# Will this change to a Trainium2 kernel pass its check?

The kernel runs 4 model parts in a row (aimv2, gmlpb, mamba370, rnnt) on the 8 cores of one Trainium2 chip. It is written with Tile and Bass and kept as a source tree under src/, which a build step joins into one file. The check builds it, runs it in the instruction-level simulator with the race detector on, and compares the outputs with a reference. The source before the change passes.

## The change

~~~diff
--- a/src/aimv2/dense.py
+++ b/src/aimv2/dense.py
@@ -74,10 +74,9 @@
         gelued = k.act.n
         for _ in range(2):
             turned = turn.copy(nc.vector, k.dve)
-        last = k.pe.n
         end = gate_up.later_out(k, 1, (k.bank[2], k.bank[4]), sums)
         finished(k, "wposT", turned)
-        finished(k, ["bank0", "bank1"], turned, (k.pe, last))
-        finished(k, "bank2", (k.dve, end), (k.pe, last))
-        finished(k, "bank3", (k.act, gelued), (k.pe, last))
+        finished(k, ["bank0", "bank1"], turned)
+        finished(k, "bank2", (k.dve, end))
+        finished(k, "bank3", (k.act, gelued))
 
--- a/src/aimv2/gate_up.py
+++ b/src/aimv2/gate_up.py
@@ -33,18 +33,22 @@
     _sums(k, pair, AHEAD[g], LAST, OWN, False)
 def later(k, g, pair):
     return _sums(k, pair, LATER[g], LAST, D)
+def _tokens(g, bank):
+    return bank[:, 0:D * LATER[g][1]].rearrange("p (i t) -> p i t", t=D)
+def later_tanh(k, g, bank, count):
+    k.pe.hold(k.nc.scalar, count)
+    k.dve.hold(k.nc.scalar)
+    return k.act(k.nc.scalar.activation(k["dth"][:, 0:LATER[g][1]], _tokens(g, bank), ACT.Tanh, scale=0.5))
+def later_mul(k, g, pair, count=0):
+    nc, (f0, cnt) = k.nc, LATER[g]
+    part = k["dpart"][:, 0:cnt]
+    k.dve(nc.vector.scalar_tensor_tensor(part, k["dth"][:, 0:cnt], 1.0, _tokens(g, pair[0]), ALU.add, ALU.mult))
+    k.pe.hold(nc.vector, count)
+    k.dve.hold(nc.vector)
+    return k.dve(nc.vector.scalar_tensor_tensor(k["hid"][:, f0:f0 + cnt, ABC:OWN], part, 0.5, _tokens(g, pair[1]), ALU.mult, ALU.mult))
 def later_out(k, g, pair, counts):
-    nc, (f0, cnt) = k.nc, LATER[g]
-    view = [p[:, 0:D * cnt].rearrange("p (i t) -> p i t", t=D) for p in pair]
-    th, part = k["dth"][:, 0:cnt], k["dpart"][:, 0:cnt]
-    k.pe.hold(nc.scalar, counts[0])
-    k.dve.hold(nc.scalar)
-    c = k.act(nc.scalar.activation(th, view[0], ACT.Tanh, scale=0.5))
-    k.act.hold(nc.vector, c)
-    k.dve(nc.vector.scalar_tensor_tensor(part, th, 1.0, view[0], ALU.add, ALU.mult))
-    k.pe.hold(nc.vector, counts[1])
-    k.dve.hold(nc.vector)
-    return k.dve(nc.vector.scalar_tensor_tensor(k["hid"][:, f0:f0 + cnt, ABC:OWN], part, 0.5, view[1], ALU.mult, ALU.mult))
+    k.act.hold(k.nc.vector, later_tanh(k, g, pair[0], counts[0]))
+    return later_mul(k, g, pair, counts[1])
 def gate_up(k, ready, behind):
     nc, act, dve, hid = k.nc, k.act, k.dve, k["hid"]
     banks = Ring([(k.bank[2 * i], k.bank[2 * i + 1]) for i in range(2)])
--- a/src/common/outputs.py
+++ b/src/common/outputs.py
@@ -29,13 +29,12 @@
     mark = k.nc.dram_tensor("mark", [1, 16], BF16)
     with k.tc.issue_after(k.nc.sync.dma_start(out=mark[:, :], in_=k["recv5_1"][0:1, 0, 0, 0:16]).ins):
         store(k, k.outs[1], y1[:])
-def late(k):
-    y0, = gather(k, ("y0_all", 768, 1024, _tokens(k["y0_0"], ABC)))
+def late(k, after):
+    with k.tc.issue_after(after.ins):
+        y0, y2, rest, y3 = gather(k, ("y0_all", 768, 1024, _tokens(k["y0_0"], ABC)), ("y2_all", 512, 1024, _tokens(k["y2"], AB)),
+                                  ("y0_rest", 512, 1024, _last(k["y0_1"])), ("y3_all", 480, 512, _halves(k["y3"])))
     store(k, k.outs[0][0:768, :], y0[:])
-    y2, = gather(k, ("y2_all", 512, 1024, _tokens(k["y2"], AB)))
     store(k, k.outs[2], y2[:])
-    rest, = gather(k, ("y0_rest", 512, 1024, _last(k["y0_1"])))
     store(k, k.outs[0][768:1280, :], rest[:])
-    y3, = gather(k, ("y3_all", 480, 512, _halves(k["y3"])))
     store(k, k.outs[3], y3[:], by=None)
 
--- a/src/gmlpb/dense_out.py
+++ b/src/gmlpb/dense_out.py
@@ -1,4 +1,5 @@
-from src.aimv2.down import first_part, release, rest_out, rest_sums
+from src.aimv2 import gate_up
+from src.aimv2.down import first_part, first_pieces, release, rest_out, rest_sums
 from src.common.dims import ABC, ALU, LN_EXP
 from src.common.pe import Feed, warm
 from src.common.section import behind, finished, section
@@ -21,23 +22,30 @@
                     dve.hold(nc.tensor, dve(nc.vector.tensor_tensor(prod[half, tiles], k["recv3_1"][half].rearrange("p (j i) t -> p i j t", i=2)[:, i], u[half, tiles], ALU.mult)))
             if g == 0:
                 dve.hold(nc.sync)
-                k.stream.issue("rback0")
+                k.stream.issue("down11")
             for t in range(4 * g, 4 * g + 4):
                 mm = nc.tensor.matmul(k.bank[5][0:ABC, :], prod[:, t, :], k[f"wout{t // 6}"][:, t % 6, :], start=False, stop=t == 11)
         c = pe(mm)
+        multiplied = gate_up.later_mul(k, 2, k.bank[0:2])
+        finished(k, "hid", (dve, multiplied))
         for h in range(2):
             k.stream.release(f"wout{h}", pe, c)
         pe.hold(nc.vector, c)
         added = dve(nc.vector.tensor_tensor(y[:], k.bank[5][0:ABC, :], k["y0_0"][:, 0:512], ALU.add))
         finished(k, "y1", (dve, added))
-        rest = Feed(rest_sums(k, k.bank[0], 0, 8))
-        rest.take(2)
+        first = Feed(first_pieces(k, 1, k.bank[7], 0, 16))
+        first.take(8)
         sent = norm_in(k, added, k.bank[6])
         finished(k, "send4", (dve, sent))
+        dve.hold(nc.tensor, multiplied)
         copied = turned(k, added, k.bank[1])
         finished(k, "y1T", (k.act, copied))
+        first.drain()
+        summed = pe.n
+        rest = Feed(rest_sums(k, k.bank[0], 0, 8))
+        rest.drain()
+        pe.hold(nc.vector, summed)
         first_part(k, k.bank[7])
-        rest.drain()
         summed = pe.n
         release(k, 0)
         last = warm(k, k.bank[4], 1, 64)
--- a/src/gmlpb/spatial.py
+++ b/src/gmlpb/spatial.py
@@ -1,5 +1,4 @@
 from src.aimv2 import gate_up
-from src.aimv2.down import first_sums
 from src.common.dims import ALU
 from src.common.section import behind, finished, section
 from src.gmlpb.config import parts
@@ -24,13 +23,11 @@
                 copied.append((k.dve, k.dve(nc.vector.scalar_tensor_tensor(k[f"send3_{q}"][:, 4 * th:4 * th + 4, :], out, k["ucols"][:, 12 + q:13 + q], off, ALU.mult, ALU.add))))
         for q in range(2):
             finished(k, f"send3_{q}", copied[2 * q + 1])
-        for b in range(4):
-            finished(k, f"bank{b}", (pe, pe.n), copied[b])
+        for b in range(2, 4):
+            finished(k, f"bank{b}", copied[b])
         behind(k)
         k.dve.hold(nc.vector)
         tap_diagonals(k)
-        sums = gate_up.later(k, 2, (k.bank[5], k.bank[6]))
-        gate_up.later_out(k, 2, (k.bank[5], k.bank[6]), sums)
-        last = first_sums(k, 1, k.bank[7], 0, 8)
-        finished(k, "bank7", (pe, last))
+        k.dve.hold(nc.tensor, copied[1][1])
+        gate_up.later_tanh(k, 2, k.bank[0], gate_up.later(k, 2, k.bank[0:2])[0])
 
--- a/src/mamba370/sequence.py
+++ b/src/mamba370/sequence.py
@@ -16,7 +16,7 @@
         p, mix, part = Project(k, s), Mix(k, s, bank[5:7]), Partial(k, s)
         in_order(k, s)
         s.need(nc.sync, "in4")
-        k.stream.issue("rup0")
+        k.stream.issue("rwo")
         rows = biases(k, k.io[0])
         p.dense("3", bank[1])
         steps.sizes(k, s, bank[7])
@@ -73,20 +73,18 @@
         link.values(k, s, bank[7])
         mix.near(2)
         mix.product(0)
-        s.need(nc.tensor, "behind")
-        tail = Feed(first_pieces(k, 1, bank[0], 8))
-        tail.take(2)
         mix.cut(3)
         mix.join(1)
         mix.far(2)
         mix.product(1)
-        tail.take(2)
         p.silu("z1")
         p.tanh("z0")
         mix.near(3)
         mix.join(2)
         mix.far(3)
         mix.product(2)
+        tail = Feed(first_pieces(k, 1, bank[0], 16))
+        s.need(nc.tensor, "behind")
         tail.take(3)
         p.silu("z0")
         mix.finish(0)
@@ -94,6 +92,7 @@
         for t in range(4):
             part.product(t, 0)
         tail.take(3)
+        summed = k.pe.n
         mix.join(3)
         mix.product(3)
         mix.finish(1)
@@ -108,6 +107,7 @@
         for t in range(4, 8):
             part.product(t, 0, 1)
             part.out(t, *(act if t % 2 else dve))
+        first_out(k, 1, bank[0], count=summed)
         finished(k, "pre", s.at["C0"])
         finished(k, "u", s.at["K1"])
         finished(k, [f"th{n}" for n in range(4)], s.at["Uz0"])
@@ -116,8 +116,6 @@
             finished(k, f"send5_{i}", *[s.at[f"O{t}"] for t in tiles], *([s.at["Q"]] if i == 1 else []))
         k.stream.release("mwo", *s.at["Y7"])
         behind(k)
-        tail.drain()
-        first_out(k, 1, bank[0])
         s.need(nc.tensor, "O3")
         warm(k, k.bank[7], 1)
 
--- a/src/rnnt/last.py
+++ b/src/rnnt/last.py
@@ -4,7 +4,7 @@
 from src.common.section import behind, finished, section
 from src.mamba370 import own
 from src.rnnt import drive, loop, mlp
-LOADS = {0: "rup1", 1: "rdn0", 3: "rdn1"}
+LOADS = {0: "rup0", 2: "rup1", 4: "rdn0", 6: "rdn1"}
 def last(k):
     nc = k.nc
     with section(k, "last"):
@@ -38,14 +38,14 @@
             if i == 8:
                 mlp.early(k, k.dve.n)
             if i == 9:
-                warm(k, k.bank[3], 2)
+                warm(k, k.bank[2], 2)
         def after(i):
             if i in (0, 4):
                 own.rows_out(k, at["rows"], k.bank[2], i // 4)
+            if i == 2:
+                at["second"] = own.add(k, scale, k.bank[3], at["sums"], "y2T1")
             if i == 7:
                 rest_out(k, k.bank[0], at["rest"], "y0_1")
-            if i == 2:
-                at["second"] = own.add(k, scale, k.bank[3], at["sums"], "y2T1")
         end = loop.loop(k, driven, first_n, between, after)
         nc.scalar.preload_act_table_set(LN_EXP)
         end = mlp.mlp(k, end)
--- a/src/rnnt/mlp.py
+++ b/src/rnnt/mlp.py
@@ -19,7 +19,7 @@
     nc, pe, act, dve = k.nc, k.pe, k.act, k.dve
     x, wide = _input(k), lambda t: t.unsqueeze(1).to_broadcast([128, 4, 64])
     bo = column(k, "rnnt_b_o", 4).unsqueeze(2).to_broadcast([128, 4, 64])
-    warm(k, k.bank[3], 1)
+    warm(k, k.bank[2], 1)
     pe.hold(nc.vector, c)
     c = dve(nc.vector.tensor_tensor(k["rxb"][:], x, bo, ALU.add))
     dve(nc.vector.tensor_tensor(k["x3"][:], x, bo, ALU.add))
@@ -27,7 +27,7 @@
     for j in range(4):
         last = nc.tensor.matmul(k.bank[1][:, 0:64], k["ones"][:], k["rxb"][:, j, :], start=j == 0, stop=j == 3)
     c = pe(last)
-    warm(k, k.bank[3], 3)
+    warm(k, k.bank[2], 3)
     pe.hold(nc.vector, c)
     dve.hold(nc.vector)
     c = dve(nc.vector.scalar_tensor_tensor(k["xc"][:], wide(k.bank[1][:, 0:64]), -1 / DIM, k["x3"][:], ALU.mult, ALU.add))
@@ -46,7 +46,7 @@
     for part in ("rxb", "xlo"):
         for j in range(4):
             _rows(k, j // 2, slice(128 * (j % 2), 128 * (j % 2) + 128), k[part][:, j, :], k["ident"][:], part == "rxb" and j % 2 == 0)
-    warm(k, k.bank[3], 2)
+    warm(k, k.bank[2], 2)
     dve.hold(nc.vector, gained)
     g, b = k["xg"], column(k, "rnnt_b_m", 4)
     dve(nc.vector.tensor_tensor(g[:], g[:], wide(k["xrs"][:]), ALU.mult))
--- a/src/schedule.py
+++ b/src/schedule.py
@@ -11,18 +11,17 @@
 from src.rnnt.last import last
 from src.rnnt import loads as rnnt_loads
 LOADS = [*gmlpb_loads.POSITION, *aimv2_loads.FIRST, *mamba_loads.W_IN, gmlpb_loads.W_OUT[0], *aimv2_loads.DOWN[0], *gmlpb_loads.W_IN,
-         gmlpb_loads.W_OUT[1], aimv2_loads.DOWN[1][0], *mamba_loads.W_OUT, rnnt_loads.GATES[2], *aimv2_loads.DOWN[1][1:], rnnt_loads.GATES[3],
-         *rnnt_loads.GATES[:2], *rnnt_loads.DENSE]
+         gmlpb_loads.W_OUT[1], *aimv2_loads.DOWN[1][:2], *mamba_loads.W_OUT, aimv2_loads.DOWN[1][2], *rnnt_loads.GATES[2:], *rnnt_loads.GATES[:2],
+         *rnnt_loads.DENSE]
 SLOT = [*range(14), 1,
         0, 2, 3,
         14,
         4, 5, 6,
         7, 0, 2,
-        8,
-        9, 13, 2,
-        10, 11, 12,
-        7, 14,
-        1, 8, 0, 3, 4]
+        8, 9, 10,
+        13, 11,
+        2, 12, 7, 14,
+        1, 8, 0, 3, 9]
 def run(k):
     attention(k)
     turn = "R e S t -> S e R t"
@@ -36,9 +35,12 @@
     arrived = k.nc.gpsimd.tensor_copy(k["ghalf"][0:1, 0:1], k["recv4"][0:1, 0, 0, 0:1])
     early = outputs.gather_early(k, arrived)
     sequence(k)
-    for h in range(2):
-        exchange.send(k, *[(k[f"recv5_{i}"][:], k[f"send5_{i}"][:], "R p S q l -> S p R q l") for i in range(2 * h, 2 * h + 2)])
+    part = lambda i: (k[f"recv5_{i}"][:], k[f"send5_{i}"][:], "R p S q l -> S p R q l")
+    exchange.send(k, part(0), part(1))
+    arrived = k.nc.gpsimd.tensor_copy(k["ghalf"][0:1, 1:2], k["recv5_1"][0:1, 0, 0, 0:1])
+    with k.tc.issue_after(arrived.ins):
+        exchange.send(k, part(2), part(3))
     outputs.store_early(k, *early)
     last(k)
-    outputs.late(k)
+    outputs.late(k, arrived)
 
~~~

## Review

The change touches the load slots, the stream order, banks, and gate_up steps. Which files does src/ hold, so that the owners of slots, banks and counters can be found?

~~~text
$ wc -l src/*
     1 src/NAME
    78 src/aimv2/attend.py
   108 src/aimv2/attention.py
     8 src/aimv2/config.py
    82 src/aimv2/dense.py
    43 src/aimv2/down.py
    69 src/aimv2/gate_up.py
    31 src/aimv2/loads.py
    44 src/aimv2/norm.py
    49 src/aimv2/plan.py
    61 src/aimv2/project.py
    43 src/aimv2/qkv.py
    40 src/aimv2/scores.py
   206 src/build.py
    19 src/common/arena.py
    40 src/common/consts.py
    10 src/common/dims.py
    22 src/common/exchange.py
    36 src/common/kit.py
    42 src/common/lanes.py
    15 src/common/norms.py
    40 src/common/outputs.py
    40 src/common/pe.py
    31 src/common/section.py
    44 src/common/stream.py
    52 src/common/vectors.py
     7 src/gmlpb/config.py
    68 src/gmlpb/dense_in.py
    48 src/gmlpb/dense_out.py
    30 src/gmlpb/loads.py
    29 src/gmlpb/offset.py
    27 src/gmlpb/plan.py
    30 src/gmlpb/position.py
    35 src/gmlpb/spatial.py
    28 src/main.py
     4 src/mamba370/config.py
    33 src/mamba370/link.py
    12 src/mamba370/loads.py
    52 src/mamba370/mix.py
    46 src/mamba370/own.py
    34 src/mamba370/partial.py
    53 src/mamba370/plan.py
    48 src/mamba370/project.py
   122 src/mamba370/sequence.py
    55 src/mamba370/steps.py
    26 src/mamba370/weights.py
     3 src/rnnt/config.py
    26 src/rnnt/drive.py
    53 src/rnnt/last.py
    14 src/rnnt/loads.py
    61 src/rnnt/loop.py
    98 src/rnnt/mlp.py
    21 src/rnnt/plan.py
    43 src/schedule.py
  2360 total
~~~

The listing gave the files, among them src/common/section.py with 31 lines. How do section, finished and behind carry the waits between sections?

~~~text
$ cat -n src/common/section.py | sed -n '1,31p'
1	from contextlib import contextmanager
2	@contextmanager
3	def section(k, name):
4	    for lane in k.lanes:
5	        lane.restart()
6	    k.stream.restart()
7	    k.used, k.early, done = {}, {}, {}
8	    with k.tc.tile_critical(name=name, done=done):
9	        yield
10	        ends = [(lane, lane.n) for lane in k.lanes if lane.n and lane not in k.loose]
11	        for tensor_name, tensor in k.used.items():
12	            for lane, count in k.early.get(tensor_name, ends):
13	                done.setdefault((lane.sem, count), []).append(tensor[:])
14	        for lane in k.lanes:
15	            if lane.n:
16	                done.setdefault((lane.sem, lane.n), [])
17	    k.used = None
18	def finished(k, names, *at):
19	    last = {}
20	    for lane, count in at:
21	        last[lane] = max(count, last.get(lane, 0))
22	    at = tuple(last.items())
23	    for n in [names] if isinstance(names, str) else names:
24	        k.early[n] = at
25	def behind(k):
26	    t = k["scrap"]
27	    k.dve(k.nc.vector.memset(t[0:1, 0:1], 0.0))
28	    k.act(k.nc.scalar.copy(t[32:33, 0:1], k["eps"][32:33, :]))
29	    if k.pool.n:
30	        k.pool.hold(k.nc.gpsimd)
31	        k.pool(k.nc.gpsimd.memset(t[64:65, 0:1], 0.0))
~~~

section.py showed that each used tensor ends at the counts given to finished, or at the ends of the strict lanes. How do restart, hold and the counts of a Lane work?

~~~text
$ cat -n src/common/lanes.py | sed -n '1,42p'
1	class Lane:
2	    def __init__(self, tc, name):
3	        self.sem, self.n, self.seen = tc.alloc_semaphore(name), 0, {}
4	    def restart(self):
5	        self.n, self.seen = 0, {}
6	    def __call__(self, inst, by=1):
7	        inst.then_inc(self.sem, by)
8	        self.n += by
9	        return self.n
10	    def dma(self, inst):
11	        return self(inst, 16)
12	    def hold(self, engine, count=None):
13	        count = self.n if count is None else count
14	        if count > self.seen.get(engine.engine, 0):
15	            engine.wait_ge(self.sem, count)
16	            self.seen[engine.engine] = count
17	class Ring:
18	    def __init__(self, items):
19	        self.items, self.turn = list(items), -1
20	        self.credit = [None] * len(self.items)
21	    def take(self, *engines):
22	        self.turn += 1
23	        credit = self.credit[self.turn % len(self.items)]
24	        for lane, count in credit or ():
25	            for engine in engines:
26	                lane.hold(engine, count)
27	        return self.items[self.turn % len(self.items)]
28	    def give(self, *credit):
29	        self.credit[self.turn % len(self.items)] = credit
30	class Steps:
31	    def __init__(self, k):
32	        self.k, self.at, self.reader = k, {}, {}
33	    def need(self, engine, *names):
34	        for name in names:
35	            lane, count = self.at[name]
36	            lane.hold(engine, count)
37	    def mark(self, name, lane, inst):
38	        self.at[name] = (lane, lane(inst))
39	    def take(self, engine, buffer, reader):
40	        if buffer in self.reader:
41	            self.need(engine, self.reader[buffer])
42	        self.reader[buffer] = reader
~~~

lanes.py showed that hold is a wait for at least the count and is skipped when the engine has seen it. How do later, later_out and their bank pairs work in gate_up.py before the change?

~~~text
$ cat -n src/aimv2/gate_up.py | sed -n '1,69p'
1	from src.common.dims import ABC, ACT, ALU, D, OWN
2	from src.common.lanes import Ring
3	AHEAD = [(0, 3), (3, 3)]
4	WHOLE = [(6, 2)]
5	PART = [(8, 5), (13, 5), (18, 4)]
6	GROUPS = AHEAD + WHOLE + PART
7	LATER = [(8, 4), (12, 5), (17, 5)]
8	FIRST, LAST, ALL = (0, ABC), (ABC, D), (0, OWN)
9	def _weight(k, which, f):
10	    if f < 20:
11	        name = f"{('gate', 'up')[which]}{f // 4}"
12	        return name, k[name][:, :, 128 * (f % 4):128 * (f % 4) + 128]
13	    return "gu5", k["gu5"][:, which, :, 128 * (f - 20):128 * (f - 20) + 128]
14	def _sums(k, pair, tiles, tokens, width, free=True):
15	    (f0, cnt), (t0, n) = tiles, tokens
16	    for f in range(f0, f0 + cnt):
17	        counts = []
18	        for which in range(2):
19	            name, w = _weight(k, which, f)
20	            k.stream.ready(k.nc.tensor, name)
21	            at = width * (f - f0) + (t0 if width == OWN else 0)
22	            for kt in range(8):
23	                last = k.nc.tensor.matmul(pair[which][:, at:at + n], w[:, kt, :], k["h2T"][:, kt, t0:t0 + n], start=kt == 0, stop=kt == 7)
24	            if f == f0 + cnt - 1 or f % 4 == 3:
25	                counts.append(k.pe(last))
26	        if free and (f % 4 == 3 or f == 21):
27	            for m in ("gate", "up") if f < 20 else ():
28	                k.stream.release(f"{m}{f // 4}", k.pe, k.pe.n)
29	            if f == 21:
30	                k.stream.release("gu5", k.pe, k.pe.n)
31	    return counts
32	def ahead(k, g, pair):
33	    _sums(k, pair, AHEAD[g], LAST, OWN, False)
34	def later(k, g, pair):
35	    return _sums(k, pair, LATER[g], LAST, D)
36	def later_out(k, g, pair, counts):
37	    nc, (f0, cnt) = k.nc, LATER[g]
38	    view = [p[:, 0:D * cnt].rearrange("p (i t) -> p i t", t=D) for p in pair]
39	    th, part = k["dth"][:, 0:cnt], k["dpart"][:, 0:cnt]
40	    k.pe.hold(nc.scalar, counts[0])
41	    k.dve.hold(nc.scalar)
42	    c = k.act(nc.scalar.activation(th, view[0], ACT.Tanh, scale=0.5))
43	    k.act.hold(nc.vector, c)
44	    k.dve(nc.vector.scalar_tensor_tensor(part, th, 1.0, view[0], ALU.add, ALU.mult))
45	    k.pe.hold(nc.vector, counts[1])
46	    k.dve.hold(nc.vector)
47	    return k.dve(nc.vector.scalar_tensor_tensor(k["hid"][:, f0:f0 + cnt, ABC:OWN], part, 0.5, view[1], ALU.mult, ALU.mult))
48	def gate_up(k, ready, behind):
49	    nc, act, dve, hid = k.nc, k.act, k.dve, k["hid"]
50	    banks = Ring([(k.bank[2 * i], k.bank[2 * i + 1]) for i in range(2)])
51	    for lane, c in ready:
52	        lane.hold(nc.tensor, c)
53	    sg_read = {}
54	    for g, (f0, cnt) in enumerate(GROUPS):
55	        pair = banks.take(nc.tensor)
56	        tokens, width = (FIRST, OWN) if g < 2 else (ALL, OWN) if g < 3 else (FIRST, ABC)
57	        read = _sums(k, pair, (f0, cnt), tokens, width, g < 3)
58	        sg = k[f"sg{g % 2}"][:].rearrange("p i t -> p (i t)")[:, 0:width * cnt].rearrange("p (i t) -> p i t", t=width)
59	        view = [p[:, 0:width * cnt].rearrange("p (i t) -> p i t", t=width) for p in pair]
60	        k.pe.hold(nc.scalar, read[0])
61	        if g >= 2:
62	            dve.hold(nc.scalar, sg_read[g - 2])
63	        c = act(nc.scalar.activation(sg, view[0], ACT.Silu))
64	        act.hold(nc.vector, c)
65	        k.pe.hold(nc.vector, read[1])
66	        sg_read[g] = dve(nc.vector.tensor_tensor(hid[:, f0:f0 + cnt, 0:width], sg, view[1], ALU.mult))
67	        banks.give((act, c), (dve, sg_read[g]))
68	        behind(g)
69	    return [sg_read[g] for g in range(len(GROUPS))]
~~~

gate_up.py line 7 gives group 2 as tiles 17 to 21. Which engines make the four entries of copied that the new spatial code waits on, and what is ahead of them?

~~~text
$ cat -n src/gmlpb/spatial.py | sed -n '1,35p'
1	from src.aimv2 import gate_up
2	from src.aimv2.down import first_sums
3	from src.common.dims import ALU
4	from src.common.section import behind, finished, section
5	from src.gmlpb.config import parts
6	from src.mamba370.weights import tap_diagonals
7	def spatial(k):
8	    nc, pe = k.nc, k.pe
9	    with section(k, "gmlpb_spatial"):
10	        recv, wposT = k["recv2"], k["wposT"]
11	        copied, started = [], False
12	        for q in range(2):
13	            for th in range(2):
14	                ps = k.bank[2 * q + th]
15	                for c in range(8):
16	                    for rows, cols in parts(q):
17	                        mm = nc.tensor.matmul(ps[rows, 0:384], recv[:, c, cols], wposT[:, c, 384 * th:384 * th + 384], start=c == 0, stop=c == 7)
18	                    if not started:
19	                        started = True
20	                        pe.hold(nc.sync, pe(mm))
21	                        k.stream.issue("down10")
22	                pe.hold(nc.vector, pe(mm))
23	                out, off = (t.rearrange("p (c t) -> p c t", c=4) for t in (ps[:, 0:384], k["goff"][:, q, 384 * th:384 * th + 384]))
24	                copied.append((k.dve, k.dve(nc.vector.scalar_tensor_tensor(k[f"send3_{q}"][:, 4 * th:4 * th + 4, :], out, k["ucols"][:, 12 + q:13 + q], off, ALU.mult, ALU.add))))
25	        for q in range(2):
26	            finished(k, f"send3_{q}", copied[2 * q + 1])
27	        for b in range(4):
28	            finished(k, f"bank{b}", (pe, pe.n), copied[b])
29	        behind(k)
30	        k.dve.hold(nc.vector)
31	        tap_diagonals(k)
32	        sums = gate_up.later(k, 2, (k.bank[5], k.bank[6]))
33	        gate_up.later_out(k, 2, (k.bank[5], k.bank[6]), sums)
34	        last = first_sums(k, 1, k.bank[7], 0, 8)
35	        finished(k, "bank7", (pe, last))
~~~

spatial.py line 24 puts the copied entries on the vector engine, so the new hold covers banks 0 and 1. How does dense_out.py use banks 0, 1, 5, 6 and 7 and when does it wait for their readers?

~~~text
$ cat -n src/gmlpb/dense_out.py | sed -n '1,48p'
1	from src.aimv2.down import first_part, release, rest_out, rest_sums
2	from src.common.dims import ABC, ALU, LN_EXP
3	from src.common.pe import Feed, warm
4	from src.common.section import behind, finished, section
5	from src.mamba370.own import norm_in, turned
6	def dense_out(k):
7	    nc, pe, dve = k.nc, k.pe, k.dve
8	    with section(k, "gmlpb_out"):
9	        nc.scalar.preload_act_table_set(LN_EXP)
10	        prod, y = k["prod"], k["y1"]
11	        u, row = k["uT"], slice(96, 97)
12	        k.stream.ready(nc.tensor, "wout0", "wout1")
13	        nc.tensor.matmul(k.bank[5][0:ABC, :], k["ones"][row, 0:ABC], k["brow"][row, 0:512], start=True, stop=False)
14	        for g in range(3):
15	            tiles = slice(4 * g, 4 * g + 4)
16	            if g < 2:
17	                dve.hold(nc.tensor, dve(nc.vector.tensor_tensor(prod[:, tiles], k["recv3_0"][:, tiles], u[:, tiles], ALU.mult)))
18	            else:
19	                for i in range(2):
20	                    half = slice(64 * i, 64 * i + 64)
21	                    dve.hold(nc.tensor, dve(nc.vector.tensor_tensor(prod[half, tiles], k["recv3_1"][half].rearrange("p (j i) t -> p i j t", i=2)[:, i], u[half, tiles], ALU.mult)))
22	            if g == 0:
23	                dve.hold(nc.sync)
24	                k.stream.issue("rback0")
25	            for t in range(4 * g, 4 * g + 4):
26	                mm = nc.tensor.matmul(k.bank[5][0:ABC, :], prod[:, t, :], k[f"wout{t // 6}"][:, t % 6, :], start=False, stop=t == 11)
27	        c = pe(mm)
28	        for h in range(2):
29	            k.stream.release(f"wout{h}", pe, c)
30	        pe.hold(nc.vector, c)
31	        added = dve(nc.vector.tensor_tensor(y[:], k.bank[5][0:ABC, :], k["y0_0"][:, 0:512], ALU.add))
32	        finished(k, "y1", (dve, added))
33	        rest = Feed(rest_sums(k, k.bank[0], 0, 8))
34	        rest.take(2)
35	        sent = norm_in(k, added, k.bank[6])
36	        finished(k, "send4", (dve, sent))
37	        copied = turned(k, added, k.bank[1])
38	        finished(k, "y1T", (k.act, copied))
39	        first_part(k, k.bank[7])
40	        rest.drain()
41	        summed = pe.n
42	        release(k, 0)
43	        last = warm(k, k.bank[4], 1, 64)
44	        k.pool(nc.gpsimd.memset(k["pre"][:, :, 0:4], 0.0))
45	        rest_out(k, k.bank[0], summed, "x1_1")
46	        finished(k, ["bank0", "bank1", "bank5", "bank6", "bank7"], (pe, summed), (dve, dve.n), (k.act, copied))
47	        finished(k, "bank4", (pe, last))
48	        behind(k)
~~~

Which lanes finish banks 0 and 1 in dense.py?

~~~text
$ cat -n src/aimv2/dense.py | sed -n '1,80p'
1	from src.aimv2 import gate_up
2	from src.aimv2.down import first_out, first_sums
3	from src.aimv2.project import Own
4	from src.common import vectors
5	from src.common.dims import ACT, GELU, LN_EXP, SILU
6	from src.common.section import finished, section
7	from src.gmlpb import dense_in
8	from src.gmlpb.loads import constants
9	from src.gmlpb.position import Turn, pad
10	from src.mamba370 import weights
11	ISSUE = {0: "wout0", 1: "down01", 2: "win1", 4: "win2", 5: "win0"}
12	def dense(k):
13	    nc = k.nc
14	    with section(k, "aimv2_dense"):
15	        own, turn = Own(k), Turn(k)
16	        rows = constants(k, k.io[0])
17	        k.stream.issue("gu5")
18	        own.last_sums()
19	        own.sums(0)
20	        own.last_root()
21	        c = own.sums(1)
22	        k.pe.hold(nc.sync, c)
23	        k.stream.issue("wpg")
24	        ready = [own.last_turn(k.bank[6])]
25	        own.root()
26	        turn.tiles(k.bank[4:6], 0)
27	        for lane, c in ready:
28	            lane.hold(nc.tensor, c)
29	        gate_up.ahead(k, 0, (k.bank[0], k.bank[1]))
30	        ready += own.turn((k.bank[7], k.bank[6]))
31	        gate_up.ahead(k, 1, (k.bank[2], k.bank[3]))
32	        k.stream.take(nc.vector)
33	        nc.scalar.preload_act_table_set(SILU)
34	        for _ in range(2):
35	            copied = turn.copy(nc.scalar, k.act)
36	        def behind(g):
37	            if g == 0:
38	                vectors.turn(k, k.bank[6:8])
39	                pad(k, nc.vector, k.dve, "wposT")
40	            if g in ISSUE:
41	                k.stream.issue(ISSUE[g])
42	            if g == 1:
43	                weights.halves(k)
44	            if 2 <= g <= 4:
45	                weights.fold(k, g - 2)
46	        ready = gate_up.gate_up(k, ready, behind)
47	        nc.scalar.preload_act_table_set(LN_EXP)
48	        k.act(nc.scalar.activation(k["hf"][:], k["hdt"][:, 1, :], ACT.Exp))
49	        copied[0].hold(nc.tensor, copied[1])
50	        k.dve.hold(nc.tensor, ready[-2])
51	        pieces = [(k.bank[0], slice(0, 384)), (k.bank[4], slice(384, 512))]
52	        counts = [first_sums(k, 0, bank, cols=cols, late=(gate_up.GROUPS[-1][0], ready[-1])) for bank, cols in pieces]
53	        sums = gate_up.later(k, 0, (k.bank[1], k.bank[2]))
54	        ready = dense_in.norm_in(k, [(lambda i=i, p=p: first_out(k, 0, *p, counts[i]), p[1]) for i, p in enumerate(pieces)], k.bank[4])
55	        k.stream.issue("wout1")
56	        nc.scalar.preload_act_table_set(GELU)
57	        left = gate_up.later_out(k, 0, (k.bank[1], k.bank[2]), sums)
58	        k.io[0].hold(nc.tensor, rows)
59	        k.io[0].hold(nc.vector, rows)
60	        done = dense_in.second_half(k, ready, [k.bank[b] for b in (0, 4, 1)], left)
61	        nc.scalar.preload_act_table_set(LN_EXP)
62	        c = dense_in.norm_second(k, done)
63	        ready = dense_in.rstd_second(k, c)
64	        send = dense_in.scale_second(k, ready)
65	        finished(k, "gvn", (k.dve, send))
66	        nc.scalar.preload_act_table_set(GELU)
67	        banks = [k.bank[b] for b in (3, 6, 7)]
68	        k.act.hold(nc.tensor, done[0])
69	        counts = dense_in.first_half(k, banks)
70	        k.act.hold(nc.tensor, done[2])
71	        turn.tiles(k.bank[0:2], 2)
72	        sums = gate_up.later(k, 1, (k.bank[2], k.bank[4]))
73	        dense_in.gelu_first(k, counts, banks)
74	        gelued = k.act.n
75	        for _ in range(2):
76	            turned = turn.copy(nc.vector, k.dve)
77	        last = k.pe.n
78	        end = gate_up.later_out(k, 1, (k.bank[2], k.bank[4]), sums)
79	        finished(k, "wposT", turned)
80	        finished(k, ["bank0", "bank1"], turned, (k.pe, last))
~~~

Open hazards: dth, dpart and hid living longer, warm on bank 2. Where does aimv2/plan.py place dth, dpart and hid?

~~~text
$ cat -n src/aimv2/plan.py | sed -n '1,49p'
1	from src.aimv2.config import DIM, T, TILES
2	from src.common.arena import CONST, EXTRA, RECV
3	from src.common.arena import WORK as W
4	from src.common.dims import ABC, BF16, D, F32, OWN
5	XN, PT = 4, 8
6	PLAN = {
7	    "hT": (W, [128, 8, T], BF16),
8	    "wqkv": (W + 20480, [128, 3, 8, 128], BF16),
9	    "qT": (W + 26624, [128, T], BF16),
10	    "kT": (W + 29184, [128, T], BF16),
11	    "v": (W + 31744, [128, 10, 132], BF16),
12	    "garows": (W + 34400, [128, 8], BF16),
13	    "ga": (W + 34400 + 256, [128, 8], F32),
14	    "stats1": (W + 34688, [128, 2, 16], F32),
15	    "junk": (W + 34816, [128, DIM], BF16),
16	    "squares": (W + 31744, [128, DIM], BF16),
17	    **{f"xn{i}": (W + 36864 + 2048 * i, [128, DIM], BF16) for i in range(XN)},
18	    **{f"xt{i}": (W + 45056 + 2048 * i, [128, DIM], BF16) for i in range(TILES)},
19	    **{f"pT{i}": (W + 38912 + 1024 * i, [128, 512], BF16) for i in range(PT)},
20	    "diag": (W + 47104, [128, 4, 128], BF16),
21	    "nmb0": (W + 48128, [128, 512], BF16),
22	    "nmb1": (W + 49152, [128, 512], BF16),
23	    "mixn": (W + 50176, [128, 4, 128], BF16),
24	    "send1a": (RECV + 14848, [128, 8, ABC], BF16),
25	    "send1b": (EXTRA + 6144, [128, 8, D], BF16),
26	    "mx": (CONST + 5216, [128, 10, 4], F32),
27	    "nm": (CONST + 5376, [128, 10], F32),
28	    "rinv": (CONST + 5440, [128, 12], F32),
29	    "recv1a": (RECV, [128, 8, ABC], BF16),
30	    "recv1b": (RECV + 1536, [128, 8, D], BF16),
31	    "x1_0": (W, [ABC, DIM], F32),
32	    "x1_1": (W + 4096, [128, 512], F32),
33	    "h2_0": (W + 6144, [ABC, DIM], BF16),
34	    "h2_1": (W + 8192, [128, 512], BF16),
35	    "h2T": (W + 9216, [128, 8, OWN], BF16),
36	    "y0_0": (W + 12352, [ABC, DIM], BF16),
37	    "y0_1": (W + 14400, [128, 512], BF16),
38	    "stats2": (W + 15424, [128, 16], F32),
39	    "hid": (W + 32768, [128, 22, OWN], BF16),
40	    "sg0": (W + 39808, [128, 3, OWN], BF16),
41	    "sg1": (W + 40768, [128, 3, OWN], BF16),
42	    "x1p": (W + 39808, [ABC, 512], F32),
43	    "dth": (W + 15488, [128, 5, D], BF16),
44	    "dpart": (W + 55968, [128, 5, D], F32),
45	    "xo_0": (W + 59136, [ABC, DIM], BF16),
46	    "xo_1": (W + 61184, [128, 512], BF16),
47	    "gm_0": (W + 62208, [ABC, DIM], BF16),
48	    "gm_1": (W + 64256, [128, 512], BF16),
49	}
~~~

Where does gmlpb/plan.py place prod, y1, recv3 and the other tiles of dense_out?

~~~text
$ cat -n src/gmlpb/plan.py | sed -n '1,27p'
1	from src.common.arena import CONST, EXTRA, RECV
2	from src.common.arena import WORK as W
3	from src.common.dims import ABC, BF16, CORES, F32
4	from src.gmlpb.config import DIM, HALF, T, TILES
5	WPP = [W + 12352, W + 13888, W + 16640, W + 18176, *(EXTRA + 1536 * i for i in range(4))]
6	PLAN = {
7	    **{f"wpp{i}": (WPP[i], [ABC, CORES, ABC], BF16) for i in range(8)},
8	    "y1": (W + 15552, [ABC, DIM], BF16),
9	    "wposT": (W + 20480, [128, CORES, T], BF16),
10	    "goff": (W + 41728, [128, 2, T], F32),
11	    "wsum": (CONST + 1632, [ABC, CORES], F32),
12	    "wdiag": (W + 51200, [ABC + 1, CORES, ABC], BF16),
13	    "prow": (RECV + 8704, [128, T], BF16),
14	    "brow": (W + 47872, [128, HALF], BF16),
15	    "gxn": (W + 50976, [ABC, DIM], BF16),
16	    "ghT": (W + 52000, [128, 4, ABC], BF16),
17	    "gstats": (W + 52768, [ABC, 32], F32),
18	    "gv": (W + 52896, [ABC, HALF], BF16),
19	    "send3_0": (W + 52896, [128, CORES, ABC], BF16),
20	    "send3_1": (W + 54432, [128, CORES, ABC], BF16),
21	    "prod": (W + 55968, [128, TILES, ABC], BF16),
22	    "gvn": (W + 59040, [ABC, HALF], BF16),
23	    "uT": (W + 62112, [128, TILES, ABC], BF16),
24	    "recv2": (RECV + 2560, [128, CORES, 192], BF16),
25	    "recv3_0": (RECV + 5632, [128, CORES, ABC], BF16),
26	    "recv3_1": (RECV + 7168, [128, CORES, ABC], BF16),
27	}
~~~

The plans show dpart at W+55968 for 1280 bytes, beside prod at the same W+55968, and dth at W+15488 beside y1 at W+15552. In the changed dense_out.py, no pe.hold(nc.vector, ...) precedes later_mul. Which banks do the steps of mlp.py use?

~~~text
$ cat -n src/rnnt/mlp.py | sed -n '1,78p'
1	from src.common.dims import ACT, ALU, SEQ, STEPS
2	from src.common.pe import mm, warm
3	from src.common.norms import rstd
4	from src.common.vectors import column
5	from src.rnnt.config import DIM, EARLY
6	def _input(k):
7	    return k.bank[7][:, 0:256].rearrange("p (j t) -> p j t", j=4)
8	def _trail(k, lo, hi, last):
9	    for j in range(4):
10	        for kt in range(4):
11	            out = mm(k, _input(k)[:, j, lo:hi], k["rwo"][:, kt, 128 * j:128 * j + 128], k["trC"][:, kt, lo:hi], False, last and kt == 3)
12	    return k.pe(out)
13	def early(k, ready):
14	    k.dve.hold(k.nc.tensor, ready)
15	    k.stream.ready(k.nc.tensor, "rwo")
16	    mm(k, _input(k), k["ident"][:], k["y2T0"][:], True)
17	    _trail(k, 0, EARLY, False)
18	def norm(k, c):
19	    nc, pe, act, dve = k.nc, k.pe, k.act, k.dve
20	    x, wide = _input(k), lambda t: t.unsqueeze(1).to_broadcast([128, 4, 64])
21	    bo = column(k, "rnnt_b_o", 4).unsqueeze(2).to_broadcast([128, 4, 64])
22	    warm(k, k.bank[3], 1)
23	    pe.hold(nc.vector, c)
24	    c = dve(nc.vector.tensor_tensor(k["rxb"][:], x, bo, ALU.add))
25	    dve(nc.vector.tensor_tensor(k["x3"][:], x, bo, ALU.add))
26	    dve.hold(nc.tensor, c)
27	    for j in range(4):
28	        last = nc.tensor.matmul(k.bank[1][:, 0:64], k["ones"][:], k["rxb"][:, j, :], start=j == 0, stop=j == 3)
29	    c = pe(last)
30	    warm(k, k.bank[3], 3)
31	    pe.hold(nc.vector, c)
32	    dve.hold(nc.vector)
33	    c = dve(nc.vector.scalar_tensor_tensor(k["xc"][:], wide(k.bank[1][:, 0:64]), -1 / DIM, k["x3"][:], ALU.mult, ALU.add))
34	    dve.hold(nc.scalar, c)
35	    squared = act(nc.scalar.activation(k["xsq"][:], k["xc"][:], ACT.Square))
36	    low = dve(nc.vector.tensor_tensor(k["xlo"][:], k["x3"][:], k["rxb"][:], ALU.subtract))
37	    dve.hold(nc.vector, c)
38	    for j in range(4):
39	        gained = dve(nc.vector.tensor_scalar(k["xg"][:, j], k["xc"][:, j], column(k, "rnnt_g_m", 4)[:, j:j + 1], None, ALU.mult))
40	    act.hold(nc.tensor, squared)
41	    for j in range(4):
42	        last = nc.tensor.matmul(k.bank[0][:, 0:64], k["ones"][:], k["xsq"][:, j, :], start=j == 0, stop=j == 3)
43	    c = pe(last)
44	    act.hold(nc.vector, rstd(k, k["xrs"][:], k.bank[0][:, 0:64], [(pe, c)], 1 / DIM))
45	    dve.hold(nc.tensor, low)
46	    for part in ("rxb", "xlo"):
47	        for j in range(4):
48	            _rows(k, j // 2, slice(128 * (j % 2), 128 * (j % 2) + 128), k[part][:, j, :], k["ident"][:], part == "rxb" and j % 2 == 0)
49	    warm(k, k.bank[3], 2)
50	    dve.hold(nc.vector, gained)
51	    g, b = k["xg"], column(k, "rnnt_b_m", 4)
52	    dve(nc.vector.tensor_tensor(g[:], g[:], wide(k["xrs"][:]), ALU.mult))
53	    dve.hold(nc.vector)
54	    for j in range(4):
55	        c = dve(nc.vector.tensor_scalar(k["rhT"][:, j], g[:, j], b[:, j:j + 1], None, ALU.add))
56	    return c
57	def up(k, ready):
58	    nc, pe, act, dve, bias = k.nc, k.pe, k.act, k.dve, column(k, "rnnt_b_mup", 16)
59	    k.stream.ready(nc.tensor, "rup0", "rup1", "rdn0", "rdn1")
60	    done = []
61	    for g in range(4):
62	        bank = k.bank[2 + g]
63	        for i in range(4):
64	            f = 4 * g + i
65	            for kt in range(4):
66	                dve.hold(nc.tensor, ready - 3 + kt)
67	                last = nc.tensor.matmul(bank[:, 64 * i:64 * i + 64], k[f"rup{f // 8}"][:, kt, 128 * (f % 8):128 * (f % 8) + 128], k["rhT"][:, kt], start=kt == 0, stop=kt == 3)
68	        c = pe(last)
69	        out = k["rhid"][:, 4 * g:4 * g + 4, :]
70	        if g % 2:
71	            pe.hold(nc.vector, c)
72	            dve.hold(nc.vector)
73	            dve(nc.vector.tensor_tensor(k["rtmp"][:], bank[:, 0:256].rearrange("p (i t) -> p i t", i=4), bias[:, 4 * g:4 * g + 4].unsqueeze(2).to_broadcast([128, 4, 64]), ALU.add))
74	            dve.hold(nc.vector)
75	            done.append((dve, dve(nc.vector.tensor_scalar(out, k["rtmp"][:], 0.0, None, ALU.max))))
76	        else:
77	            pe.hold(nc.scalar, c)
78	            for i in range(4):
~~~

Which bank does _rows in mlp.py write, between the warm calls that move to bank 2?

~~~text
$ cat -n src/rnnt/mlp.py | sed -n '78,98p'
78	            for i in range(4):
79	                last = nc.scalar.activation(out[:, i], bank[:, 64 * i:64 * i + 64], ACT.Relu, bias=bias[:, 4 * g + i:4 * g + i + 1])
80	            done.append((act, act(last)))
81	    return done
82	def _rows(k, j, cols, lhsT, rhs, start, stop=False):
83	    return mm(k, k.bank[6][64 * j:64 * j + 64, cols], lhsT, rhs, start, stop)
84	def down(k, done):
85	    nc, pe, dve, bank = k.nc, k.pe, k.dve, k.bank[6]
86	    for f in range(16):
87	        lane, c = done[f // 4]
88	        lane.hold(nc.tensor, c)
89	        for j in range(2):
90	            last = _rows(k, j, slice(0, 256), k["rhid"][:, f, :], k[f"rdn{f // 8}"][:, f % 8, 256 * j:256 * j + 256], False, f == 15)
91	    c = pe(last)
92	    for name in ("rwo", "rup0", "rup1", "rdn0", "rdn1"):
93	        k.stream.release(name, pe, c)
94	    pe.hold(nc.vector, c)
95	    return dve(nc.vector.tensor_tensor(k["y3"][:], bank[:, 0:256], k["bmd"][:], ALU.add))
96	def mlp(k, ready):
97	    k.dve.hold(k.nc.tensor, ready)
98	    return down(k, up(k, norm(k, _trail(k, EARLY, SEQ * STEPS, True))))
~~~

mlp.py line 83 puts _rows in bank 6 and norm uses banks 0, 1 and 7, so warm on bank 2 misses those results. Which numbers are ABC and D, which fix the bytes of prod, dpart and dth?

~~~text
$ cat -n src/common/dims.py | sed -n '1,10p'
1	from concourse import mybir
2	BF16, F32 = mybir.dt.bfloat16, mybir.dt.float32
3	ACT, ALU, AX = mybir.ActivationFunctionType, mybir.AluOpType, mybir.AxisListType
4	CORES = 8
5	LN_EXP, SILU, GELU, SIGMOID = "natural_log_exp_and_others", "silu_and_others", "gelu_apprx_tanh_and_others", "sigmoid_and_others"
6	STEPS, SEQ = 10, 6
7	A, B, C, D = 60, 4, 32, 64
8	AB, ABC, OWN = A + B, A + B + C, A + B + C + D
9	def rows_a(t, width):
10	    return t[0:480, 0:width].rearrange("(i c j) f -> c i j f", i=STEPS, c=CORES, j=SEQ)
~~~

dims.py gives A 60, B 4, C 32 and D 64, so ABC is 96. With these sizes, prod and dpart share bytes while the tensor engine may still read prod. Does the check of the changed kernel report that overwrite?

## Verdict

1. The change splits gate_up.later_out: spatial keeps the sums and tanh, in banks 0 and 1, and dense_out runs later_mul after its output matmuls.
2. Before, the vector engine wrote dpart inside spatial, and the section boundary separated it from prod.
3. Plans: dpart is W+55968 plus 5*64*4 = 1280 bytes; prod starts at W+55968 with 192 bytes per tile, so tiles 0 to 6 share bytes. The tensor engine reads them in dense_out.py line 26. Now later_mul writes dpart with no wait on pe: pe.hold(vector, c) stands after it, and its own hold has count 0 and follows the first write. This hazard likely fires.
4. dth (W+15488, 640 bytes) overlaps y1 (W+15552), but the vector engine holds on its own count between reading dth and writing y1. How the build treats the overlap was not seen.
5. Banks 0 and 1: copied[1][1] covers both readers in spatial; holding tensor on multiplied covers their reuse in dense_out. In dense, turned, end and gelued follow the bank readers.
6. Bank 2 warm: norm uses banks 0, 1, 6 and 7.
7. Open: the split exchange and late gathers, and whether rows_out in bank 2 ends before the warm. Step 3 weighs most: a data race.

Forecast: data race.

## The check

~~~text
tile_stack_aimv2_gmlpb_mamba370_rnnt.py: 52 modules, 2214 lines
E   concourse.bass_interp.WorkerRaceCondition: Worker process crashed during simulation: 1 (exit code 1), 3 (exit code 1), 4 (exit code 1), 5 (exit code 1), 6 (exit code 1), 8 (exit code 1)
E   Worker 1 raised bass_rust.RaceCondition: Single-core race (core 0)
E   WRITE(timed_kernel/dpart_2138) without proper synchronization with prior op READ(timed_kernel/prod_2607) which is PE instruction #1409, but this WRITE is only synchronized with PE instructions through #1407.
E   Prior Instruction I-2615 :  PE Matmult wait:S[slot14]>=16 out=[dt.float32@bank5_set:[[512, 96], [1, 512]]] in=[dt.bfloat16@timed_kernel/wout0_1586_set:[[3072, 128], [1, 512]], dt.bfloat16@timed_kernel/prod_2607_set:[[1152, 128], [1, 96]]] start_tensor_calc=False stop_tensor_calc=False tile_size=(128, 128) tile_position=(0, 0)  layer=timed_kernel
E   Current Instruction I-2633 : DVE TensorScalarPtr wait:S[DMAHOSTGEN1_88]>=32 out=[dt.float32@timed_kernel/dpart_2138_set:[[320, 128], [1, 320]]] in=[dt.bfloat16@timed_kernel/dth_2135_set:[[320, 128], [1, 320]], 1, dt.float32@bank0_set:[[512, 128], [1, 320]]] op0=AluOpType.add reverse0=False op1=AluOpType.mult reverse1=False apply_transpose=False is_tensor_scalar_addr=False is_scalar_tensor_tensor=True is_tensor_tensor_scan=False negate_second_output=False  update:S[dve]++1 layer=timed_kernel
E   Prior READ AP: PhysicalAccessPattern(ap=[[1152, 128], [1, 96]], offset=0, dtype=dt.bfloat16, dynamic_ap_info=None, memref='timed_kernel/prod_2607', memsetref='timed_kernel/prod_2607_set', shape_register=None, bass_ap=None)
E   Current WRITE AP: PhysicalAccessPattern(ap=[[320, 128], [1, 320]], offset=0, dtype=dt.float32, dynamic_ap_info=None, memref='timed_kernel/dpart_2138', memsetref='timed_kernel/dpart_2138_set', shape_register=None, bass_ap=None)
E   Shadow view of prior READ:1750
E   Shadow view of current WRITE:1607
E   Prior Instruction Traceback:
E     File "test_sim_stack_aimv2_gmlpb_mamba370_rnnt.py", line 1161, in test_tile_stack_aimv2_gmlpb_mamba370_rnnt
E       _rtest()
E     File "test_sim_stack_aimv2_gmlpb_mamba370_rnnt.py", line 867, in test_tile_stack_aimv2_gmlpb_mamba370_rnnt
E       _ret = tile_stack_aimv2_gmlpb_mamba370_rnnt_kernel(tc, ins, outs)
E     File "src/main.py:28, in tile_stack_aimv2_gmlpb_mamba370_rnnt_kernel
E       schedule__run(k)
E     File "src/schedule.py:33, in schedule__run
E       gmlpb_dense_out__dense_out(k)
E     File "src/gmlpb/dense_out.py:27, in gmlpb_dense_out__dense_out
E       mm = nc.tensor.matmul(k.bank[5][0:common_dims__ABC, :], prod[:, t, :], k[f"wout{t // 6}"][:, t % 6, :], start=False, stop=t == 11)
E   Current Instruction Traceback:
E     File "test_sim_stack_aimv2_gmlpb_mamba370_rnnt.py", line 1161, in test_tile_stack_aimv2_gmlpb_mamba370_rnnt
E       _rtest()
E     File "test_sim_stack_aimv2_gmlpb_mamba370_rnnt.py", line 867, in test_tile_stack_aimv2_gmlpb_mamba370_rnnt
E       _ret = tile_stack_aimv2_gmlpb_mamba370_rnnt_kernel(tc, ins, outs)
E     File "src/main.py:28, in tile_stack_aimv2_gmlpb_mamba370_rnnt_kernel
E       schedule__run(k)
E     File "src/schedule.py:33, in schedule__run
E       gmlpb_dense_out__dense_out(k)
E     File "src/gmlpb/dense_out.py:29, in gmlpb_dense_out__dense_out
E       multiplied = aimv2_gate_up__later_mul(k, 2, k.bank[0:2])
E     File "src/aimv2/gate_up.py:45, in aimv2_gate_up__later_mul
E       k.dve(nc.vector.scalar_tensor_tensor(part, k["dth"][:, 0:cnt], 1.0, aimv2_gate_up___tokens(g, pair[0]), common_dims__ALU.add, common_dims__ALU.mult))
E   caused by RuntimeError: in instruction I-2633: OpDebugInfo(OpDebugInfoData { op_name: None, tensorizer_id: None, filename: Some("tile_stack_aimv2_gmlpb_mamba370_rnnt.py"), lineno: Some(1111), bass_funcname: Some("aimv2_gate_up__later_mul"), kernel_name: Some("test_tile_stack_aimv2_gmlpb_mamba370_rnnt:timed_kernel"), 
E   (The other workers' errors are in this exception's `raised`, and on stderr.)
1 failed
~~~

## Finding the cause

The run confirmed the dpart overwrite as a race: instruction I-2633 on the vector engine is synchronized with tensor instructions through #1407, while #1409 reads prod. The wait on c now stands after later_mul. Does a wait placed before later_mul let the check pass?

The race detector names a vector-engine write of dpart in later_mul that is unordered with a tensor-engine read of prod. Both tiles start at W+55968 (aimv2/plan.py line 44, gmlpb/plan.py line 21); dpart's 1280 bytes cover tiles 0 to 6 of prod at 192 bytes each. The change moved the multiplication out of spatial and placed it in dense_out directly after c = pe(mm). Its first write of dpart has no tensor wait: the hold inside later_mul has count 0 and comes after that write, and pe.hold(nc.vector, c) follows the call. Moving that wait ahead of later_mul orders every output matmul that reads prod before the write. The multiplication stays ahead of the write of y1, whose bytes overlap dth.

~~~diff
--- a/src/gmlpb/dense_out.py
+++ b/src/gmlpb/dense_out.py
@@ -26,11 +26,11 @@
             for t in range(4 * g, 4 * g + 4):
                 mm = nc.tensor.matmul(k.bank[5][0:ABC, :], prod[:, t, :], k[f"wout{t // 6}"][:, t % 6, :], start=False, stop=t == 11)
         c = pe(mm)
+        pe.hold(nc.vector, c)
         multiplied = gate_up.later_mul(k, 2, k.bank[0:2])
         finished(k, "hid", (dve, multiplied))
         for h in range(2):
             k.stream.release(f"wout{h}", pe, c)
-        pe.hold(nc.vector, c)
         added = dve(nc.vector.tensor_tensor(y[:], k.bank[5][0:ABC, :], k["y0_0"][:, 0:512], ALU.add))
         finished(k, "y1", (dve, added))
         first = Feed(first_pieces(k, 1, k.bank[7], 0, 16))
~~~

The race between dpart and prod should go away, since the vector engine then waits for the last output matmul before it writes dpart. The check likely passes; the open points are the arrival of mwo in sequence, the bytes of ghalf and the split exchange with the late gathers.

~~~text
tile_stack_aimv2_gmlpb_mamba370_rnnt.py: 52 modules, 2214 lines
Relative error of output 0 in the simulator: 3.362e-03
Relative error of output 1 in the simulator: 5.265e-03
Relative error of output 2 in the simulator: 7.131e-03
Relative error of output 3 in the simulator: 8.382e-03
1 passed
~~~

The fix was run again with one part left out at a time (lines of the changed kernel):
- src/gmlpb/dense_out.py:29: needed; without it: E   concourse.bass_interp.WorkerRaceCondition: Worker process crashed during simulation: 2 (exit code 1), 3 (exit code 1), 7 (exit code 1)
- src/gmlpb/dense_out.py:33: not needed, the check passes without it.

What is left of the fix, which passes:

~~~diff
--- a/src/gmlpb/dense_out.py
+++ b/src/gmlpb/dense_out.py
@@ -26,6 +26,7 @@
             for t in range(4 * g, 4 * g + 4):
                 mm = nc.tensor.matmul(k.bank[5][0:ABC, :], prod[:, t, :], k[f"wout{t // 6}"][:, t % 6, :], start=False, stop=t == 11)
         c = pe(mm)
+        pe.hold(nc.vector, c)
         multiplied = gate_up.later_mul(k, 2, k.bank[0:2])
         finished(k, "hid", (dve, multiplied))
         for h in range(2):
~~~

## Why

In the changed src/gmlpb/dense_out.py, later_mul follows c = pe(mm) directly. Its first vector-engine instruction writes dpart, which starts at W+55968 like prod, while output matmuls may still read prod. No hold on pe stands before that write: the one inside later_mul comes after it and, with count 0, adds no wait, and pe.hold(nc.vector, c) followed the call. The run reported a RaceCondition: the write of dpart was synchronized with PE instructions only through #1407, and #1409 reads prod. With pe.hold(nc.vector, c) ahead of later_mul the check passed; without that line it failed with WorkerRaceCondition. In these runs the shared bytes raced when the wait on the matmuls reading prod came after the dpart write, and held with the two uses in separate sections or with that wait first.

Read before the verdict: src/common/section.py:1-31, src/common/lanes.py:1-42, src/aimv2/gate_up.py:1-69, src/gmlpb/spatial.py:1-35, src/gmlpb/dense_out.py:1-48, src/aimv2/dense.py:1-80, src/aimv2/plan.py:1-49, src/gmlpb/plan.py:1-27, src/rnnt/mlp.py:1-78, src/rnnt/mlp.py:78-98, src/common/dims.py:1-10.
